# Will this change to a Trainium2 kernel pass its check?

The kernel runs 3 model parts in a row (ditl, santa, persimmon) on the 8 cores of one Trainium2 chip. It is written with Tile and Bass and kept as a source tree under src/, which a build step joins into one file. The check builds it, runs it in the instruction-level simulator with the race detector on, and compares the outputs with a reference. The source before the change passes.

## The change

~~~diff
--- a/src/common/norm.py
+++ b/src/common/norm.py
@@ -25,6 +25,7 @@
 def level(nc, s, out, x, w, groups, eps, minus_half, power, pairs, bank, idle=lambda: None):
     at, v, r, acts = 6 * groups, power[:, 0:1], power[:, 1:2], s.act.n
     mean, mean2, neg = (w[:, at + i : at + i + 1] for i in (2, 3, 4))
+    idle()
     nc.tensor.wait_ge(s.dve.sem, s.dve.n)
     n = s.pe.up(nc.tensor.matmul(bank[:, 0:2], pairs[:], w[:, at : at + 2], start=True, stop=True))
     nc.vector.wait_ge(s.pe.sem, n)
--- a/src/persimmon/keys.py
+++ b/src/persimmon/keys.py
@@ -1,7 +1,7 @@
 from src.common.groups import Groups
 from src.common.section import section
 from src.common.types import BF16
-def turn(env, m, ns, which, banks=(1, 3, 6, 7)):
+def turn(env, m, ns, which, banks=(6, 7, 4, 5)):
     nc, a, c = env.nc, env.arena, env.consts
     with section(env, "c_keys", which) as s:
         groups = Groups(env, s, banks)
--- a/src/santa/layer.py
+++ b/src/santa/layer.py
@@ -48,19 +48,18 @@
     with tc.collective(replica_groups=ALL, shared_outs=landing, sems=5) as cc:
         rest, one, two = out.Products(env, m, 0, (1, 3, 6, 7)), ln.Second(env, m, 1, c.power3), ln.Second(env, m, 0, c.power4)
         out.products(env, rest, 3, 1)
-        give(cc, 0, m, 0, 0)
         out.sums(env, m, 1, 0, x, 0)
         out.products(env, rest, 3, 1)
-        give(cc, 0, m, 0, 1)
         with section(env, "b_ln2", 0) as s:
             out.add(env, m, s, 1, 1, x)
             one.spread(s)
-            one.level(s, lambda: rest.run(s, 2, dve=False))
+            turns = iter((2, 2, 2, 0))
+            one.level(s, lambda: rest.run(s, next(turns), dve=False))
             env.nc.tensor.wait_ge(s.dve.sem, s.dve.n)
             one.turn(s, gains)
         exchange.gather(cc, 2, m.h2s1[:], m.h21[:], "R p k i -> S p R k i")
-        give(cc, 0, m, 0, 2)
-        give(cc, 0, m, 0, 3)
+        for i in range(4):
+            give(cc, 0, m, 0, i)
         env.stream.behind(m.h21)
         weights.down(env)
         persimmon.coefficients(env)
@@ -68,11 +67,11 @@
         out.add_bias(env, m, 1)
         ffn.up(env, m, 1, 0, env.b_up)
         env.stream.pause()
-        out.sums(env, m, 0, 0, x, 1)
         ffn.up(env, m, 1, 1, env.b_up)
         env.stream.pause()
+        out.sums(env, m, 0, 0, x, 0)
         ditl.finish(env, cc, 4)
-        with section(env, "b_ln2b", 0) as s:
+        with section(env, "b_ln2b", 1) as s:
             out.add(env, m, s, 0, 1, x)
             two.spread(s)
         ffn.up(env, m, 1, 2, env.b_up, two.level)
--- a/src/santa/out.py
+++ b/src/santa/out.py
@@ -17,7 +17,7 @@
         self.env, self.m, self.g, self.banks, self.at, self.busy = env, m, g, banks, 0, {}
     def run(self, s, n, dve=True):
         nc, m, g, w, mix = self.env.nc, self.m, self.g, self.env.stream.get("b_o"), (self.m.mix0, self.m.mix1)[self.g]
-        for self.at in range(self.at, self.at + n):
+        for _ in range(n):
             nb, j, b = ORDER[self.at // 3], self.at % 3, self.banks[self.at % len(self.banks)]
             count, value, before = self.busy.get(b, (None, 0, None))
             if before is s:
@@ -29,7 +29,7 @@
             eng.wait_ge(s.pe.sem, s.pe.up(last))
             self.busy[b] = (count, count.up(copy(part[:, j, :], bank)), s)
             s.free(count, part, self.env.arena.psum[b])
-        self.at += 1
+            self.at += 1
         s.free(s.pe, mix, w)
 def products(env, p, n, which):
     with section(env, "b_out", which) as s:
~~~

## Review

The change touches norm.py, keys.py, layer.py and out.py. This look reads lines 1 to 80 of src/santa/layer.py: in what order do the sections, collectives and bank users stand there?

~~~text
$ cat -n src/santa/layer.py | sed -n '1,80p'
1	from src.common import exchange, warm
2	from src.common.section import section
3	from src.common.types import ALL
4	from src.ditl import layer as ditl
5	from src.persimmon import layer as persimmon
6	from src.persimmon import weights as persimmon_weights
7	from src.santa import attention, ffn, fold, ln, out, plan, qkv, weights
8	def load(env):
9	    env.santa = env.arena.table("b", plan.TABLE)
10	    env.pack_b = fold.load(env, env.santa)
11	    out.build(env, env.santa)
12	def early(env):
13	    nc, m = env.nc, env.santa
14	    env.pack_b.turn(nc, env.arena.bank(3), env.consts.ident)
15	    fold.bias(env, m)
16	    weights.out(env)
17	def give(cc, slot, m, g, i):
18	    nb = out.ORDER[i]
19	    zs = [getattr(m, f"zo{g}{n}")[:] for n in out.ORDER[i - 1 : i + 1]] if i % 2 else None
20	    exchange.scatter(cc, slot + i // 2, getattr(m, f"zo{g}{nb}")[:], getattr(m, f"po{g}{nb}")[:], "R (S i) t f -> S (R i) t f", i=16, wait=i % 2 == 1, acquire=zs)
21	def attention_half(env):
22	    tc, m, x, c = env.tc, env.santa, env.ditl.y, env.consts
23	    landing = [m.xs0[:], m.xs1[:], m.kvs[:]] + [getattr(m, f"zo1{n}")[:] for n in range(4)]
24	    with tc.collective(replica_groups=ALL, shared_outs=landing, sems=5) as cc:
25	        warm.up(env, 2, 7)
26	        ln.first(env, m, x)
27	        exchange.gather(cc, 0, m.xs1[:], m.xt[:, 1], "R p k i -> S p R k i")
28	        env.pack_b.out(env.nc, m.cols[:], "b_q", "b_m")
29	        fold.bias_out(env, m)
30	        qkv.keys_values(env, m)
31	        exchange.gather(cc, 1, m.kvs[:], m.kv[:], "R p k t -> S p R k t")
32	        exchange.gather(cc, 2, m.xs0[:], m.xt[:, 0], "R p k i -> S p R k i")
33	        out.load(env, m)
34	        persimmon.load(env)
35	        env.stream.behind(m.xt, m.kv)
36	        persimmon_weights.keys(env)
37	        weights.up(env, (0, 1))
38	        warm.up(env, 24, 3)
39	        qkv.later(env, m)
40	        attention.run(env, m, out.Products(env, m, 1, (1, 3)))
41	        for i in range(4):
42	            give(cc, 3, m, 1, i)
43	    env.stream.behind(*(getattr(m, f"po1{n}") for n in range(4)))
44	    weights.up(env, (2, 3))
45	    at = {name: env.pack_b.at[name][0] for name in env.pack_b.at}
46	    env.b_up, gains = at["b_up"], (at["g_m"], at["b_m"])
47	    landing = [getattr(m, f"zo0{n}")[:] for n in range(4)] + [m.h2s1[:], m.h2s0[:], env.y0_all[:, :, :]]
48	    with tc.collective(replica_groups=ALL, shared_outs=landing, sems=5) as cc:
49	        rest, one, two = out.Products(env, m, 0, (1, 3, 6, 7)), ln.Second(env, m, 1, c.power3), ln.Second(env, m, 0, c.power4)
50	        out.products(env, rest, 3, 1)
51	        give(cc, 0, m, 0, 0)
52	        out.sums(env, m, 1, 0, x, 0)
53	        out.products(env, rest, 3, 1)
54	        give(cc, 0, m, 0, 1)
55	        with section(env, "b_ln2", 0) as s:
56	            out.add(env, m, s, 1, 1, x)
57	            one.spread(s)
58	            one.level(s, lambda: rest.run(s, 2, dve=False))
59	            env.nc.tensor.wait_ge(s.dve.sem, s.dve.n)
60	            one.turn(s, gains)
61	        exchange.gather(cc, 2, m.h2s1[:], m.h21[:], "R p k i -> S p R k i")
62	        give(cc, 0, m, 0, 2)
63	        give(cc, 0, m, 0, 3)
64	        env.stream.behind(m.h21)
65	        weights.down(env)
66	        persimmon.coefficients(env)
67	        persimmon.turn_keys(env, range(12), 0)
68	        out.add_bias(env, m, 1)
69	        ffn.up(env, m, 1, 0, env.b_up)
70	        env.stream.pause()
71	        out.sums(env, m, 0, 0, x, 1)
72	        ffn.up(env, m, 1, 1, env.b_up)
73	        env.stream.pause()
74	        ditl.finish(env, cc, 4)
75	        with section(env, "b_ln2b", 0) as s:
76	            out.add(env, m, s, 0, 1, x)
77	            two.spread(s)
78	        ffn.up(env, m, 1, 2, env.b_up, two.level)
79	        env.stream.pause()
80	        with section(env, "b_ln2c", 1) as s:
~~~

Lines 47 to 78 of src/santa/layer.py show give, out.sums, section b_ln2, turn_keys and b_ln2b in the order the change rearranges. This look reads src/santa/out.py: how do run, products, sums and add wait, free and pick their banks and their section side?

~~~text
$ cat -n src/santa/out.py | sed -n '1,80p'
1	from src.common import bias
2	from src.common.section import section
3	from src.common.types import ADD
4	ORDER = (0, 2, 1, 3)
5	def load(env, m):
6	    halves = [env.ins[name][h : h + 1024] for name in ("santa_b_o", "santa_b_down") for h in (0, 1024)]
7	    bias.load(env.nc.sync, m.brow, halves)
8	def build(env, m):
9	    nc, c = env.nc, env.consts
10	    for lo in (0, 64):
11	        rows = slice(lo, lo + 64)
12	        wide = lambda t: t[rows, rows].unsqueeze(1).broadcast_to([64, 2, 64])
13	        nc.vector.tensor_scalar_mul(m.pairs32[rows].rearrange("p (b f) -> p b f", b=2), wide(c.ident32), 0.5)
14	        nc.vector.tensor_copy(m.pairs16[rows].rearrange("p (b f) -> p b f", b=2), wide(c.ident))
15	class Products:
16	    def __init__(self, env, m, g, banks):
17	        self.env, self.m, self.g, self.banks, self.at, self.busy = env, m, g, banks, 0, {}
18	    def run(self, s, n, dve=True):
19	        nc, m, g, w, mix = self.env.nc, self.m, self.g, self.env.stream.get("b_o"), (self.m.mix0, self.m.mix1)[self.g]
20	        for self.at in range(self.at, self.at + n):
21	            nb, j, b = ORDER[self.at // 3], self.at % 3, self.banks[self.at % len(self.banks)]
22	            count, value, before = self.busy.get(b, (None, 0, None))
23	            if before is s:
24	                nc.tensor.wait_ge(count.sem, value)
25	            bank, part = self.env.arena.bank(b), getattr(m, f"po{g}{nb}")
26	            for h in range(2):
27	                last = nc.tensor.matmul(bank, mix[:, h, 128 * j : 128 * j + 128], w[:, h, 512 * nb : 512 * nb + 512], start=h == 0, stop=h == 1)
28	            eng, count, copy = ((nc.scalar, s.act, nc.scalar.copy), (nc.vector, s.dve, nc.vector.tensor_copy))[self.at % 2 and dve]
29	            eng.wait_ge(s.pe.sem, s.pe.up(last))
30	            self.busy[b] = (count, count.up(copy(part[:, j, :], bank)), s)
31	            s.free(count, part, self.env.arena.psum[b])
32	        self.at += 1
33	        s.free(s.pe, mix, w)
34	def products(env, p, n, which):
35	    with section(env, "b_out", which) as s:
36	        p.run(s, n)
37	def add(env, m, s, g, pair, x):
38	    nc, c, b = env.nc, env.consts, 4 + 2 * (1 - g) + pair
39	    ps, own, cols = env.arena.bank(b), slice(64 * g, 64 * g + 64), slice(512 * pair, 512 * pair + 512)
40	    nc.tensor.matmul(ps, m.pairs16[own], x[own, cols], start=True, stop=False, skip_group_check=True)
41	    halves = [(h, slice(64 * h, 64 * h + 48)) for h in range(2)]
42	    for h, rows in halves:
43	        nc.tensor.matmul(ps[rows], c.ones[32 * h : 32 * h + 1, 0:48], m.brow[32 * h : 32 * h + 1, cols], start=False, stop=False, skip_group_check=True)
44	    zs = [getattr(m, f"zo{g}{pair + 2 * h}") for h in range(2)]
45	    for t in range(3):
46	        for h, rows in halves:
47	            last = nc.tensor.matmul(ps[rows], c.fold[:, t, :], zs[h][:, t, :], start=False, stop=t == 2, skip_group_check=True)
48	    nc.vector.wait_ge(s.pe.sem, s.pe.up(last))
49	    n = s.dve.up(nc.vector.bn_stats(out=work(m, g)[:, 6 * pair : 6 * pair + 6], in_=ps))
50	    nc.scalar.wait_ge(s.dve.sem, n)
51	    x1 = (m.x10, m.x11)[g]
52	    s.act.up(nc.scalar.copy(x1[:, cols], ps))
53	    s.free(s.pe, m.pairs16, x, m.brow, c.ones, c.fold, *zs)
54	    s.free(s.dve, m.work)
55	    s.free(s.act, x1, *env.arena.banks(b))
56	def work(m, g):
57	    return m.work[:, 32 * g : 32 * g + 32]
58	def sums(env, m, g, pair, x, which):
59	    with section(env, "b_x1", which) as s:
60	        add(env, m, s, g, pair, x)
61	def add_bias(env, m, g):
62	    nc, a, c, x1 = env.nc, env.arena, env.consts, (m.x10, m.x11)[g]
63	    with section(env, "b_bd", 0) as s:
64	        for pair in range(2):
65	            b, cols = 6 + pair, slice(512 * pair, 512 * pair + 512)
66	            for h in range(2):
67	                p = slice(64 + 32 * h, 65 + 32 * h)
68	                last = nc.tensor.matmul(a.bank(b)[64 * h : 64 * h + 64], c.ones[p, 0:64], m.brow[p, cols], start=True, stop=True)
69	            nc.vector.wait_ge(s.pe.sem, s.pe.up(last))
70	            s.dve.up(nc.vector.tensor_tensor(out=x1[:, cols], in0=a.bank(b), in1=x1[:, cols], op=ADD))
71	            s.free(s.dve, *a.banks(b))
72	        s.free(s.pe, m.brow, c.ones)
73	        s.free(s.dve, x1)
~~~

The order of sections is known from src/santa/layer.py lines 47 to 78, including section sides such as b_ln2 0 and b_ln2b 0. This look reads src/common/section.py: what does the side number of a section select?

~~~text
$ cat -n src/common/section.py | sed -n '1,80p'
1	from contextlib import contextmanager
2	ENGINES = ("pe", "act", "dve", "pool", "sp")
3	class Count:
4	    def __init__(self, sem):
5	        self.sem, self.n = sem, 0
6	    def up(self, inst, by=1):
7	        inst.then_inc(self.sem, by)
8	        self.n += by
9	        return self.n
10	class Section:
11	    def __init__(self, sems, done):
12	        self.done = done
13	        for name, sem in zip(ENGINES, sems):
14	            setattr(self, name, Count(sem))
15	    def free(self, count, *tensors, at=None):
16	        self.done.setdefault((count.sem, count.n if at is None else at), []).extend(t[:] for t in tensors)
17	@contextmanager
18	def section(env, name, which=0):
19	    done = {}
20	    s = Section(env.sems[which], done)
21	    with env.tc.tile_critical(name=name, done=done):
22	        yield s
23	        for e in ENGINES:
24	            c = getattr(s, e)
25	            if c.n:
26	                done.setdefault((c.sem, c.n), [])
~~~

This look reads src/common/norm.py: where does the added idle() stand relative to the other idle calls and to the PE and DVE counts?

~~~text
$ cat -n src/common/norm.py | sed -n '1,80p'
1	from src.common.types import ADD, BF16, MUL, POW, SUB
2	def stats(nc, s, x, work, i):
3	    return s.dve.up(nc.vector.bn_stats(out=work[:, 6 * i : 6 * i + 6], in_=x))
4	def normalise(nc, s, out, x, work, groups, eps, minus_half, power, rows=slice(0, 128), idle=lambda count, n: None):
5	    w, at, v, r = work[rows], 6 * groups, power[rows, 0:1], power[rows, 1:2]
6	    nc.vector.wait_ge(s.dve.sem, s.dve.n)
7	    idle(s.dve, 2)
8	    n = s.dve.up(nc.vector.bn_aggr(out=w[:, at : at + 2], in_=w[:, :at]))
9	    nc.vector.wait_ge(s.dve.sem, n)
10	    n = s.dve.up(nc.vector.tensor_scalar(out=v, in0=w[:, at + 1 : at + 2], scalar1=eps, scalar2=None, op0=ADD))
11	    idle(s.dve, 4)
12	    nc.gpsimd.wait_ge(s.dve.sem, n)
13	    n = s.pool.up(nc.gpsimd.tensor_tensor(out=r, in0=v, in1=minus_half[rows], op=POW))
14	    idle(s.pool, 2)
15	    nc.vector.wait_ge(s.pool.sem, n)
16	    return [s.dve.up(nc.vector.tensor_scalar(out=out[:, i * 512 : (i + 1) * 512], in0=part, scalar1=w[:, at : at + 1], scalar2=r, op0=SUB, op1=MUL))
17	            for i, part in enumerate(x)]
18	def square(nc, s, w, groups):
19	    at = 6 * groups
20	    nc.vector.wait_ge(s.dve.sem, s.dve.n)
21	    n = s.dve.up(nc.vector.bn_aggr(out=w[:, at : at + 2], in_=w[:, :at]))
22	    nc.vector.wait_ge(s.dve.sem, n)
23	    m, v = w[:, at : at + 1], w[:, at + 1 : at + 2]
24	    s.dve.up(nc.vector.scalar_tensor_tensor(out=v, in0=m, scalar=m, in1=v, op0=MUL, op1=ADD))
25	def level(nc, s, out, x, w, groups, eps, minus_half, power, pairs, bank, idle=lambda: None):
26	    at, v, r, acts = 6 * groups, power[:, 0:1], power[:, 1:2], s.act.n
27	    mean, mean2, neg = (w[:, at + i : at + i + 1] for i in (2, 3, 4))
28	    nc.tensor.wait_ge(s.dve.sem, s.dve.n)
29	    n = s.pe.up(nc.tensor.matmul(bank[:, 0:2], pairs[:], w[:, at : at + 2], start=True, stop=True))
30	    nc.vector.wait_ge(s.pe.sem, n)
31	    step = lambda inst: nc.vector.wait_ge(s.dve.sem, s.dve.up(inst))
32	    step(nc.vector.tensor_copy(w[:, at + 2 : at + 4], bank[:, 0:2]))
33	    idle()
34	    step(nc.vector.scalar_tensor_tensor(out=neg, in0=mean, scalar=mean, in1=mean2, op0=MUL, op1=SUB))
35	    n = s.dve.up(nc.vector.tensor_scalar(out=v, in0=neg, scalar1=-1.0, scalar2=eps, op0=MUL, op1=ADD))
36	    nc.gpsimd.wait_ge(s.dve.sem, n)
37	    n = s.pool.up(nc.gpsimd.tensor_tensor(out=r, in0=v, in1=minus_half[:], op=POW))
38	    idle()
39	    nc.vector.wait_ge(s.pool.sem, n)
40	    nc.vector.wait_ge(s.act.sem, acts)
41	    for i, part in enumerate(x):
42	        s.dve.up(nc.vector.tensor_scalar(out=out[:, i * 512 : (i + 1) * 512], in0=part, scalar1=mean, scalar2=r, op0=SUB, op1=MUL))
43	    idle()
44	def chunks(x):
45	    return [x[:, i : i + 512] for i in range(0, x.shape[1], 512)]
46	def places(env, first, n):
47	    return [(env.arena.bank(first + 2 * (k // 8) + (k % 8 > 4)).bitcast(BF16)[:, at * 128 : (at + 1) * 128]) for k in range(n) for at in ((k % 8) % 5,)]
48	def turn(nc, s, banks, cols, ident, ready):
49	    for k, (dst, src) in enumerate(zip(banks, cols)):
50	        if k % 4 == 0:
51	            nc.tensor.wait_ge(s.dve.sem, ready[k // 4])
52	        last = nc.tensor.transpose(dst, src, ident)
53	        if k % 8 in (4, 7):
54	            yield s.pe.up(last)
~~~

ln.Second is built at src/santa/layer.py line 49. This look reads src/santa/ln.py: how does level of Second call norm.level, and which banks do level and turn take?

~~~text
$ cat -n src/santa/ln.py | sed -n '1,80p'
1	from src.common import norm, warm
2	from src.common.section import section
3	from src.common.types import ACT, ADD, BF16, MUL
4	from src.santa import config as cfg
5	from src.santa import out
6	def halves(ap):
7	    return ap.rearrange("p k (g i) -> p g k i", g=2)[:, :, :, 0:48]
8	def first(env, m, x):
9	    nc, c, a = env.nc, env.consts, env.arena
10	    with section(env, "b_ln1") as s:
11	        ready = norm.normalise(nc, s, m.xn[:], norm.chunks(x), m.work, 3, cfg.EPS, c.minus_half, c.power2, idle=warm.pace(env, 7))[-1]
12	        banks = norm.places(env, 0, 8)
13	        one, two = norm.turn(nc, s, banks, [m.xn[:, k:1024:8] for k in range(8)], c.ident[:], [ready] * 2)
14	        for i, (eng, up, n, lo, hi, copy) in enumerate(((nc.vector, s.dve, one, 0, 5, nc.vector.tensor_copy), (nc.scalar, s.act, two, 5, 8, nc.scalar.copy))):
15	            eng.wait_ge(s.pe.sem, n)
16	            src = halves(a.bank(i).bitcast(BF16)[:, 0 : (hi - lo) * 128].rearrange("p (k t) -> p k t", k=hi - lo))
17	            up.up(copy(m.xt[:, :, lo:hi, :], src))
18	        nc.scalar.preload_act_table(ACT.Exp)
19	        s.free(s.dve, x, m.xn, m.work, m.xt, c.power2, *a.banks(0))
20	        s.free(s.act, m.xt, *a.banks(0))
21	        s.free(s.pe, c.ident, m.xn, c.ones, c.blocks, *a.banks(7))
22	        s.free(s.pool, c.power2, c.minus_half)
23	class Second:
24	    def __init__(self, env, m, g, power):
25	        self.env, self.m, self.g, self.nc, self.w, self.power = env, m, g, env.nc, out.work(m, g), power
26	    def spread(self, s):
27	        norm.square(self.nc, s, self.w, 2)
28	        s.free(s.dve, self.m.work)
29	    def level(self, s, idle=lambda: None):
30	        m, c, g = self.m, self.env.consts, self.g
31	        x1, xn = ((m.x10, m.xn20), (m.x11, m.xn21))[g]
32	        norm.level(self.nc, s, xn[:], norm.chunks(x1), self.w, 2, cfg.EPS, c.minus_half, self.power, m.pairs32, self.env.arena.bank(0), idle)
33	        s.free(s.pe, m.pairs32)
34	        s.free(s.dve, x1, xn, m.work, self.power, *self.env.arena.banks(0))
35	        s.free(s.pool, self.power, c.minus_half)
36	    def turn(self, s, cols):
37	        nc, m, c, a, g = self.nc, self.m, self.env.consts, self.env.arena, self.g
38	        xn, h2 = ((m.xn20, m.h20), (m.xn21, m.h21))[g]
39	        for b, ks in ((0, range(0, 5)), (2, range(5, 8))):
40	            tiles = [a.bank(b).bitcast(BF16)[:, 128 * i : 128 * i + 128] for i in range(len(ks))]
41	            for dst, k in zip(tiles, ks):
42	                last = nc.tensor.transpose(dst, xn[:, 128 * k : 128 * k + 128], c.ident[:])
43	            n = s.pe.up(last)
44	            (nc.vector, nc.scalar)[b // 2].wait_ge(s.pe.sem, n)
45	            for src, k in zip(tiles, ks):
46	                for h in range(2):
47	                    tile = k + 8 * h
48	                    gain, shift = (m.cols[:, i + tile : i + tile + 1] for i in cols)
49	                    if b == 0:
50	                        s.dve.up(nc.vector.tensor_scalar(out=h2[:, tile, :], in0=src[:, 64 * h : 64 * h + 48], scalar1=gain, scalar2=shift, op0=MUL, op1=ADD))
51	                    else:
52	                        s.act.up(nc.scalar.activation(h2[:, tile, :], src[:, 64 * h : 64 * h + 48], ACT.Identity, bias=shift, scale=gain))
53	        s.free(s.pe, xn, c.ident)
54	        s.free(s.dve, h2, m.cols, *a.banks(0))
55	        s.free(s.act, h2, m.cols, *a.banks(2))
~~~

src/common/norm.py lines 33, 38 and 43 show three idle calls, and the change adds a fourth; src/santa/out.py line 38 puts group 0 sums in banks 6 and 7, group 1 in 4 and 5. This look asks which banks, section sides and waits src/persimmon/keys.py uses.

~~~text
$ cat -n src/persimmon/keys.py | sed -n '1,60p'
1	from src.common.groups import Groups
2	from src.common.section import section
3	from src.common.types import BF16
4	def turn(env, m, ns, which, banks=(1, 3, 6, 7)):
5	    nc, a, c = env.nc, env.arena, env.consts
6	    with section(env, "c_keys", which) as s:
7	        groups = Groups(env, s, banks)
8	        for n in ns:
9	            kr = env.stream.get(f"c_k{n // 4}")
10	            pair = kr[:, 2 * (n % 4) : 2 * (n % 4) + 2, :]
11	            def matmuls(bank):
12	                for i in range(8):
13	                    last = nc.tensor.transpose(bank.bitcast(BF16)[:, i * 128 : (i + 1) * 128], pair[:, i // 4, (i % 4) * 128 : (i % 4 + 1) * 128], c.ident[:])
14	                return last
15	            eng, up, copy = ((nc.vector, s.dve, nc.vector.tensor_copy), (nc.scalar, s.act, nc.scalar.copy))[n % 2 and n < 11]
16	            groups.run(matmuls, (eng, up, lambda bank: [copy(pair.rearrange("p g f -> p (g f)"), bank.bitcast(BF16))]))
17	            if n % 4 == 3 or n == ns[-1]:
18	                for up in (s.pe, s.dve, s.act):
19	                    s.free(up, kr)
20	        s.free(s.pe, c.ident)
21	        s.free(s.dve, *a.banks(*banks))
22	        s.free(s.act, *a.banks(*banks))
~~~

The constructor Groups(env, s, banks) in the change takes the new tuple (6, 7, 4, 5). This look asks how src/common/groups.py picks a bank, waits for its reader and frees it.

~~~text
$ cat -n src/common/groups.py | sed -n '1,60p'
1	class Groups:
2	    def __init__(self, env, s, banks):
3	        self.env, self.s, self.banks, self.at = env, s, banks, 0
4	        self.freed = {b: None for b in banks}
5	    def run(self, matmuls, *outs):
6	        b = self.banks[self.at % len(self.banks)]
7	        self.at += 1
8	        for count, n in self.freed[b] or ():
9	            self.env.nc.tensor.wait_ge(count.sem, n)
10	        bank = self.env.arena.bank(b)
11	        n = self.s.pe.up(matmuls(bank))
12	        self.freed[b] = []
13	        for engine, count, f in outs:
14	            engine.wait_ge(self.s.pe.sem, n)
15	            for inst in f(bank):
16	                count.up(inst)
17	            self.freed[b].append((count, count.n))
18	        return bank
~~~

src/santa/layer.py line 78 passes two.level into ffn.up, and the calls of level now run idle four times. This look asks what src/santa/ffn.py passes as idle, and which section side and banks its up calls use.

~~~text
$ cat -n src/santa/ffn.py | sed -n '1,80p'
1	from src.common.groups import Groups
2	from src.common.section import section
3	from src.common.types import ACT, ADD
4	from src.santa import config as cfg
5	def gelu(env, m, s, g, n, bank, bias):
6	    out = getattr(m, f"hid{g}{n // 2}")[:, n % 2, :].rearrange("p (t s i) -> p s t i", t=3, s=8)
7	    return env.nc.scalar.activation(out, bank[:, 0:384].rearrange("p (s t i) -> p s t i", s=8, t=3), ACT.Gelu_apprx_tanh, bias=m.cols[:, bias + n : bias + n + 1])
8	def up(env, m, g, part, bias, between=None):
9	    nc, a, h2s = env.nc, env.arena, (m.h2s0, m.h2s1)[g]
10	    ws = [env.stream.get(f"b_up{j}") for j in range(4)]
11	    with section(env, f"b_up{g}{part}", part % 2) as s:
12	        groups = Groups(env, s, (4, 5))
13	        for n in (2 * part, 2 * part + 1):
14	            def matmuls(bank):
15	                for k in range(cfg.KT):
16	                    last = nc.tensor.matmul(bank[:, 0:384], ws[k // 4][:, k % 4, n * 128 : (n + 1) * 128], h2s[:, :, k, :], start=k == 0, stop=k == cfg.KT - 1)
17	                return last
18	            groups.run(matmuls, (nc.scalar, s.act, lambda bank: [gelu(env, m, s, g, n, bank, bias)]))
19	            s.free(s.act, a.psum[4 + n % 2])
20	            if between and n % 2 == 0:
21	                between(s)
22	        if g == 0 and part == 3:
23	            nc.scalar.preload_act_table(ACT.Exp)
24	        env.stream.go(nc.tensor)
25	        s.free(s.pe, h2s, *ws)
26	        s.free(s.act, getattr(m, f"hid{g}{part}"), m.cols)
27	def down(env, m, g, nb, between=None):
28	    nc, a, hids = env.nc, env.arena, [getattr(m, f"hid{g}{i}") for i in range(4)]
29	    part = getattr(m, f"part{g}{nb % (4, 3)[g]}")
30	    ws = [env.stream.get(f"b_down{j}") for j in range(4)]
31	    with section(env, f"b_down{g}{nb}", nb % 2) as s:
32	        groups = Groups(env, s, (6, 7) if nb % 2 == 0 else (7, 6))
33	        for t in range(3):
34	            def matmuls(bank):
35	                for k in range(cfg.HID):
36	                    last = nc.tensor.matmul(bank, hids[k // 2][:, k % 2, t * 128 : (t + 1) * 128], ws[k // 2][:, k % 2, nb * 512 : (nb + 1) * 512], start=k == 0, stop=k == cfg.HID - 1)
37	                return last
38	            groups.run(matmuls, (nc.scalar, s.act, lambda bank: [nc.scalar.copy(part[:, t, :], bank)]))
39	            if between:
40	                between(s, t)
41	            s.free(s.act, a.psum[groups.banks[t % 2]])
42	        env.stream.go(nc.tensor)
43	        s.free(s.pe, *hids, *ws)
44	        s.free(s.act, part)
45	    return part
46	def add_up(env, m, g, nb, which, b, stats=None):
47	    nc, a, fold, rows = env.nc, env.arena, env.consts.fold, slice(64 * (nb // 2), 64 * (nb // 2) + 48)
48	    z, ps, cols = getattr(m, f"z{nb}"), env.arena.bank(b), slice(nb % 2 * 512, nb % 2 * 512 + 512)
49	    y, x1 = (m.ya, m.yb)[nb % 2], (m.x10, m.x11)[g]
50	    with section(env, f"b_sum{g}{nb}", which) as s:
51	        for t in range(3):
52	            last = nc.tensor.matmul(ps[rows], fold[:, t, :], z[:, t, :], start=t == 0, stop=t == 2)
53	        if g == 0 and nb == 3:
54	            env.stream.go(nc.tensor)
55	        nc.vector.wait_ge(s.pe.sem, s.pe.up(last))
56	        n = s.dve.up(nc.vector.tensor_tensor(out=y[rows], in0=ps[rows], in1=x1[rows, cols], op=ADD))
57	        s.free(s.dve, *a.banks(b))
58	        if stats is not None:
59	            nc.vector.wait_ge(s.dve.sem, n)
60	            s.dve.up(nc.vector.bn_stats(out=stats[rows, 6 * (nb % 2) : 6 * (nb % 2) + 6], in_=y[rows]))
61	            s.free(s.dve, stats)
62	        s.free(s.pe, z, fold)
63	        s.free(s.dve, y, x1)
64	    return y[rows]
~~~

src/santa/layer.py lines 17 to 20 pass wait and acquire into exchange.scatter, and the change issues four gives after the gather. This look asks how src/common/exchange.py queues, waits and signals each scatter and gather.

~~~text
$ cat -n src/common/exchange.py | sed -n '1,80p'
1	from contextlib import contextmanager
2	from concourse import mybir
3	from concourse.replica_groups import get_cc_xor_peer_info
4	from src.common.types import CORES
5	class Due:
6	    total = {}
7	def _land(cc, slot, inc, wait, acquire, sources=()):
8	    key = (id(cc), slot)
9	    Due.total[key] = Due.total.get(key, 0) + inc
10	    if wait:
11	        cc.wait_inc(cc.sems[slot], Due.total.pop(key), acquire=acquire if isinstance(acquire, list) else [acquire], acquire_for_writing=list(sources))
12	def gather(cc, slot, dst, src, pattern, wait=True, acquire=None):
13	    inc = cc.remote_dma_broadcast_einops(dst, src, remote_sem=cc.sems[slot], repeat=pattern)
14	    _land(cc, slot, inc, wait, dst if acquire is None else acquire)
15	def scatter(cc, slot, dst, src, pattern, wait=True, acquire=None, **sizes):
16	    inc = cc.remote_dma_broadcast_einops(dst, src, remote_sem=cc.sems[slot], rearrange=pattern, sizes=sizes or None)
17	    _land(cc, slot, inc, wait, dst if acquire is None else acquire)
18	def to_core_0(env, cc, slot, dst, src, whole):
19	    for arm in env.tc.SwitchCoreId([mybir.EngineType.Pool], n=128):
20	        rank = arm.logical % CORES
21	        peers = [get_cc_xor_peer_info(arm.logical - rank + r, r, node_id_4=arm.node_id_4) for r in range(CORES)]
22	        to = peers[rank]
23	        cc.remote_dma(dst[rank], src, remote_sem=cc.sems[slot], pid=to.peer_pid, routing_id=to.peer_routing_id, dma_engine_mask=to.peer_dma_mask)
24	        if rank == 0:
25	            cc.wait_inc(cc.sems[slot], sum(p.peer_dma_mask.bit_count() for p in peers), acquire=[whole])
26	def from_core_7(env, cc, slot, dst, src):
27	    for arm in env.tc.SwitchCoreId([mybir.EngineType.Pool], n=128):
28	        rank = arm.logical % CORES
29	        peers = [get_cc_xor_peer_info(arm.logical - rank + 7, 7 ^ r, node_id_4=arm.node_id_4) for r in range(CORES)]
30	        for r, to in enumerate(peers if rank == 7 else ()):
31	            cc.remote_dma(dst, src(r), remote_sem=cc.sems[slot], pid=to.peer_pid, routing_id=to.peer_routing_id, dma_engine_mask=to.peer_dma_mask)
32	        cc.wait_inc(cc.sems[slot], peers[rank].peer_dma_mask.bit_count(), acquire=[dst])
33	@contextmanager
34	def on_core_0(env):
35	    with env.tc.If(env.pid == 0):
36	        yield
~~~

src/common/section.py line 21 opens env.tc.tile_critical with a done map. The done map of a section is known from src/common/section.py lines 15 to 26 but its treatment is not. This look asks which pages under docs/ describe tile_critical.

~~~text
$ grep -rnE critical docs
(library or docs, not printed)
~~~

The grep pointed to docs/trainium-docs/programming-models/02-tile.md lines 118 to 155. This look asks what the docs lines say of entry waits and done counts.

~~~text
$ cat -n docs/trainium-docs/programming-models/02-tile.md | sed -n '116,182p'
(library or docs, not printed)
~~~

The moved b_x1 section reads zo00 and zo02 and writes x10 and work, by src/santa/out.py lines 37 to 55, and the moved gives read po0 tiles. This look asks where src/santa/plan.py places these and what shares their bytes.

~~~text
$ cat -n src/santa/plan.py | sed -n '1,80p'
1	from src.common.types import BF16, F32, KB
2	A = 4 * KB
3	T = A + 196 * KB
4	SLOTS = [A + (100 + 8 * i) * KB for i in range(12)]
5	TABLE = {
6	    "wf": ([128, 8, 512], BF16, A + 44 * KB),
7	    "ga": ([128, 2, 2, 8], BF16, A + 58 * KB + 512),
8	    "ga32": ([128, 2, 2, 8], F32, A + 58 * KB + 576),
9	    "fold": ([128, 2, 256], F32, A + 59 * KB),
10	    "rows": ([44, 128], BF16, A + 96 * KB),
11	    "cols": ([128, 44], F32, T + 6688),
12	    "bias": ([128, 4], F32, T + 6880),
13	    "work": ([128, 64], F32, A + 8 * KB),
14	    "brow": ([128, 1024], BF16, A),
15	    "xn": ([128, 1024], BF16, A + 6 * KB),
16	    "xt": ([128, 2, 8, 48], BF16, A + 40 * KB),
17	    "xs0": ([128, 8, 8, 48], BF16, A + 12 * KB),
18	    "xs1": ([128, 8, 8, 48], BF16, A + 18 * KB),
19	    "kv": ([128, 2, 96], BF16, A + 42 * KB),
20	    "kvs": ([128, 8, 2, 96], BF16, A + 64 * KB),
21	    "q": ([128, 2, 768], BF16, A + 28 * KB),
22	    "kt": ([128, 768], BF16, A + 31 * KB),
23	    "vt": ([128, 768], BF16, A + 32 * KB + 512),
24	    "v": ([128, 6, 128], BF16, A + 34 * KB),
25	    "p": ([128, 3, 768], BF16, A + 18 * KB),
26	    "pt": ([128, 2, 768], BF16, A + 24 * KB),
27	    "mixq": ([128, 2, 128], BF16, A + 52 * KB),
28	    "nm": ([128, 12], F32, A + 52 * KB + 512),
29	    "sums": ([128, 12], F32, A + 52 * KB + 576),
30	    "rec": ([128, 12], F32, A + 52 * KB + 640),
31	    "mix0": ([128, 2, 384], BF16, A + 3 * KB + 512),
32	    "mix1": ([128, 2, 384], BF16, A + 2 * KB),
33	    "pairs32": ([128, 128], F32, A + 27 * KB),
34	    "pairs16": ([128, 128], BF16, A + 27 * KB + 512),
35	    **{f"po1{i}": ([128, 3, 512], BF16, SLOTS[5 + i // 2] + i % 2 * 3 * KB) for i in range(4)},
36	    **{f"po0{i}": ([128, 3, 512], BF16, A + (18, 21, 28, 31)[i] * KB) for i in range(4)},
37	    **{f"zo{g}{i}": ([128, 3, 512], BF16, SLOTS[8 + 2 * g + i // 2] + i % 2 * 3 * KB) for g in range(2) for i in range(4)},
38	    "x11": ([128, 1024], F32, A + 12 * KB),
39	    "x10": ([128, 1024], F32, A + 16 * KB),
40	    "xn21": ([128, 1024], BF16, A + 36 * KB),
41	    "xn20": ([128, 1024], BF16, A + 2 * KB),
42	    "h21": ([128, 16, 48], BF16, A + 24 * KB),
43	    "h20": ([128, 16, 48], BF16, A + 25 * KB + 512),
44	    "h2s1": ([128, 8, 16, 48], BF16, A + 40 * KB),
45	    "h2s0": ([128, 8, 16, 48], BF16, A + 52 * KB),
46	    **{f"hid{g}{i}": ([128, 2, 384], BF16, A + (28 + 6 * g) * KB + 1536 * i) for g in range(2) for i in range(4)},
47	    **{f"part1{i}": ([128, 3, 512], BF16, A + (20, 23, 0)[i] * KB) for i in range(3)},
48	    **{f"part0{i}": ([128, 3, 512], BF16, A + (52 + 3 * i) * KB) for i in range(4)},
49	    **{f"z{i}": ([128, 3, 512], BF16, A + (64 + 3 * i) * KB) for i in range(4)},
50	    "ya": ([128, 512], BF16, A + 5 * KB),
51	    "yb": ([128, 512], BF16, A + 6 * KB),
52	}
~~~

src/santa/plan.py lines 35 to 50 put po00 at A+18 KB over the upper half of x10 at A+16 KB, and zo0 in slots 8 and 9. Open: how remote sends release their source reads was not read. Does the changed kernel pass?

## Verdict

1. Products.run: at now advances per product; b_ln2's calls use 2, 2, 2, 0, again six products. The four idle calls of norm.level match four turns; dve=False keeps copies on ACT.
2. Early idle: acts is taken at norm.py line 26 before it, so line 40 still waits for the x1 copy; line 28's wait still stands before the matmul. PE increments stay in queue order. Banks 6 and 7 at products 10 and 11 keep the wait of out.py line 24.
3. Keys in 6, 7, 4, 5: Groups waits inside; keys.py lines 21 and 22 list both readers' counts; out.py lines 31 and 55 list the earlier ones. Tile makes b_bd and b_up10 wait.
4. Gives after the gather: po00, po02 (A+18, A+28 KB) are clear of x11, xn21, h21 and h2s1. h21 needs no zo0 arrival: b_x1 and b_ln2 read zo1 tiles, which the earlier collective delivers.
5. Late b_x1: zo00, zo02 lie in slots 8 and 9, hid11 at A+35.5 KB. x10 over po00 is an alias pair traced after the sends; the sends' source release was not read.
6. b_ln2b on side 1: this weighs most. level in b_up12 waits for count 0 of side 0. Work and x10 are listed at out.py lines 54, 55 and ln.py line 28, so the waits that Tile adds likely order them.
7. Likely passes.

Forecast: passes.

## The check

~~~text
tile_stack_ditl_santa_persimmon.py: 50 modules, 1999 lines
Relative error of output 0 in the simulator: 2.409e-03
Relative error of output 1 in the simulator: 4.862e-03
Relative error of output 2 in the simulator: 5.115e-03
1 passed
~~~

## What the pass rests on

The check passed the changed kernel with relative errors up to 5.115e-03. The chosen guard is src/santa/ln.py line 28, which lists work at the last DVE count of b_ln2b, now on side 1 while b_up12 counts on side 0. Does the kernel fail when that one listing is gone?

Line 28 of src/santa/ln.py tells Tile that b_ln2b has finished with work after the two DVE instructions of norm.square. In b_up12, norm.level's own PE wait asks for count 0 of side 0, so it no longer covers b_ln2b on side 1. Without line 28, out.py line 54 still lists work after bn_stats, at count 1. The PE matmul then likely waits for that count alone, and its read of mean and square is not ordered with DVE's writes at norm.py lines 21 and 24: a data race.

~~~diff
--- a/src/santa/ln.py
+++ b/src/santa/ln.py
@@ -25,7 +25,6 @@
         self.env, self.m, self.g, self.nc, self.w, self.power = env, m, g, env.nc, out.work(m, g), power
     def spread(self, s):
         norm.square(self.nc, s, self.w, 2)
-        s.free(s.dve, self.m.work)
     def level(self, s, idle=lambda: None):
         m, c, g = self.m, self.env.consts, self.g
         x1, xn = ((m.x10, m.xn20), (m.x11, m.xn21))[g]
~~~

The build likely succeeds, and the race detector likely stops the run with a RaceCondition on b_work between a DVE write of norm.square in b_ln2b and the PE matmul of norm.level in b_up12.

~~~text
tile_stack_ditl_santa_persimmon.py: 50 modules, 1998 lines
E   concourse.bass_interp.WorkerRaceCondition: Worker process crashed during simulation: 1 (exit code 1), 2 (exit code 1), 3 (exit code 1), 4 (exit code 1), 5 (exit code 1), 6 (exit code 1), 7 (exit code 1), 8 (exit code 1)
E   Worker 1 raised bass_rust.RaceCondition: Single-core race (core 0)
E   READ(timed_kernel/b_work_1334) without proper synchronization with prior op WRITE(timed_kernel/b_work_1334) which is DVE instruction #264, but this READ is only synchronized with DVE instructions through #263.
E   Prior Instruction I-3374 : DVE BNStatsAggregate wait:S[dve1]>=109 out=[dt.float32@timed_kernel/b_work_1334_set+12:[[64, 128], [1, 2]]] in=[dt.float32@timed_kernel/b_work_1334_set:[[64, 128], [1, 12]]]  update:S[dve1]++1 layer=timed_kernel
E   Current Instruction I-3402 :  PE Matmult wait:S[dve0]>=127 out=[dt.float32@pair0_set:[[1024, 128], [1, 2]]] in=[dt.float32@timed_kernel/b_work_1334_set+12:[[64, 128], [1, 2]], dt.float32@timed_kernel/b_pairs32_1354_set:[[128, 128], [1, 128]]] start_tensor_calc=True stop_tensor_calc=True tile_size=(128, 128) tile_position=(0, 0)  update:S[pe0]++1 layer=timed_kernel
E   Prior WRITE AP: PhysicalAccessPattern(ap=[[64, 128], [1, 2]], offset=12, dtype=dt.float32, dynamic_ap_info=None, memref='timed_kernel/b_work_1334', memsetref='timed_kernel/b_work_1334_set', shape_register=None, bass_ap=None)
E   Current READ AP: PhysicalAccessPattern(ap=[[64, 128], [1, 2]], offset=12, dtype=dt.float32, dynamic_ap_info=None, memref='timed_kernel/b_work_1334', memsetref='timed_kernel/b_work_1334_set', shape_register=None, bass_ap=None)
E   Shadow view of prior WRITE:66
E   Shadow view of current READ:66
E   Prior Instruction Traceback:
E     File "test_sim_stack_ditl_santa_persimmon.py", line 1161, in test_tile_stack_ditl_santa_persimmon
E       _rtest()
E     File "test_sim_stack_ditl_santa_persimmon.py", line 867, in test_tile_stack_ditl_santa_persimmon
E       _ret = tile_stack_ditl_santa_persimmon_kernel(tc, ins, outs)
E     File "src/main.py:24, in tile_stack_ditl_santa_persimmon_kernel
E       schedule__run(env)
E     File "src/schedule.py:8, in schedule__run
E       santa_layer__attention_half(env)
E     File "src/santa/layer.py:76, in santa_layer__attention_half
E       two.spread(s)
E     File "src/santa/ln.py:27, in spread
E       common_norm__square(self.nc, s, self.w, 2)
E     File "src/common/norm.py:21, in common_norm__square
E       n = s.dve.up(nc.vector.bn_aggr(out=w[:, at : at + 2], in_=w[:, :at]))
E   Current Instruction Traceback:
E     File "test_sim_stack_ditl_santa_persimmon.py", line 1161, in test_tile_stack_ditl_santa_persimmon
E       _rtest()
E     File "test_sim_stack_ditl_santa_persimmon.py", line 867, in test_tile_stack_ditl_santa_persimmon
E       _ret = tile_stack_ditl_santa_persimmon_kernel(tc, ins, outs)
E     File "src/main.py:24, in tile_stack_ditl_santa_persimmon_kernel
E       schedule__run(env)
E     File "src/schedule.py:8, in schedule__run
E       santa_layer__attention_half(env)
E     File "src/santa/layer.py:77, in santa_layer__attention_half
E       santa_ffn__up(env, m, 1, 2, env.b_up, two.level)
E     File "src/santa/ffn.py:21, in santa_ffn__up
E       between(s)
E     File "src/santa/ln.py:31, in level
E       common_norm__level(self.nc, s, xn[:], common_norm__chunks(x1), self.w, 2, santa_config__EPS, c.minus_half, self.power, m.pairs32, self.env.arena.bank(0), idle)
E     File "src/common/norm.py:30, in common_norm__level
E       n = s.pe.up(nc.tensor.matmul(bank[:, 0:2], pairs[:], w[:, at : at + 2], start=True, stop=True))
E   caused by RuntimeError: in instruction I-3402: OpDebugInfo(OpDebugInfoData { op_name: None, tensorizer_id: None, filename: Some("tile_stack_ditl_santa_persimmon.py"), lineno: Some(630), bass_funcname: Some("common_norm__level"), kernel_name: Some("test_tile_stack_ditl_santa_persimmon:timed_kernel"), 
E   (The other workers' errors are in this exception's `raised`, and on stderr.)
1 failed
~~~

## Why

The change moves b_ln2b to side 1 while b_up12 stays on side 0, so the PE wait of norm.level in src/common/norm.py, on dve0, does not cover b_ln2b's DVE writes to work, which count on dve1. Line 28 of src/santa/ln.py lists work after norm.square; without it, the listing left in b_ln2b, src/santa/out.py line 54, comes before norm.square. With line 28 the changed kernel passed; without it came RaceCondition: the PE Matmult, waiting for dve0 at 127, read work synchronized with DVE only through #263, while bn_aggr was #264. The runs do not isolate the other changes, nor was line 28 removed with b_ln2b on side 0. In these runs, b_up12's read of work held with work listed after norm.square's last write, and raced when, with the sides different, that listing was gone.

Read before the verdict: src/santa/layer.py:1-80, src/santa/out.py:1-80, src/common/section.py:1-80, src/common/norm.py:1-80, src/santa/ln.py:1-80, src/persimmon/keys.py:1-60, src/common/groups.py:1-60, src/santa/ffn.py:1-80, src/common/exchange.py:1-80, docs/trainium-docs/programming-models/02-tile.md:116-182, src/santa/plan.py:1-80.
